# Will this change to a Trainium2 kernel pass its check?

The kernel runs 3 model parts in a row (vith, minicpm2, bitnet) on the 8 cores of one Trainium2 chip. It is written with Tile and Bass and kept as a source tree under src/, which a build step joins into one file. The check builds it, runs it in the instruction-level simulator with the race detector on, and compares the outputs with a reference. The source before the change passes.

## The change

~~~diff
--- a/src/bitnet/plan.py
+++ b/src/bitnet/plan.py
@@ -16,14 +16,14 @@
     Load("b_wu", "bitnet_w_up", "(p k) n -> p k n"),
 ]
 def plan(a):
-    a.buf("b_kn", (P, PAIRS // 4, 4, c.HD), BF16, "v_qkv", "m_ffnB")
-    a.buf("b_kT", (P, PAIRS, PAST), BF16, "m_qkvB", "b_attn")
+    a.buf("b_kn", (P, PAIRS // 4, 4, c.HD), BF16, "v_ffnA", "m_ffnB")
+    a.buf("b_kT", (P, PAIRS, PAST), BF16, "m_ffnA2", "b_attn")
     a.buf("b_vn", (PAST, PAIRS, c.HD), BF16, "m_qkvB", "b_attn")
     a.buf("b_wqkv", (P, c.TILES, Q_OWN + 2 * KV_OWN), BF16, "m_qkvA", "b_qkv")
     a.buf("b_wo", (P, c.TILES, Q_OWN), BF16, "m_ffnA", "b_out")
     a.buf("b_wg", (P, c.TILES, FF_OWN), BF16, "m_ffnB2", "b_ffn")
     a.buf("b_wu", (P, c.TILES, FF_OWN), BF16, "b_attn", "b_ffn")
-    a.buf("b_wd", (c.FF_P, CORES, c.FF_TILES, Q_OWN), BF16, "b_attn", "end")
+    a.buf("b_wd", (c.FF_P, CORES, c.FF_TILES, Q_OWN), BF16, "b_out", "end")
     a.buf("b_rope", (P, P), BF16, "start", "b_attn")
     a.buf("b_gm", (c.T, Q_OWN), BF16, "start", "b_out")
     a.buf("b_rms", (P, c.T), F32, "b_out", "b_ffn")
--- a/src/minicpm2/plan.py
+++ b/src/minicpm2/plan.py
@@ -21,8 +21,8 @@
     a.buf("m_cs", (P, 2, 2, c.T), BF16, "start", "m_qkvB")
     a.buf("m_perm", (P, P), BF16, "start", "m_qkvB")
     a.buf("m_sign", (P, 3), F32, "start", "v_attn")
-    a.buf("m_wqkv", (P, c.TILES, Q + 2 * K), BF16, "v_qkv", "m_qkvB")
-    a.buf("m_wo", (MIX_P, MIX_TILES, c.D), BF16, "v_qkv", "m_ffnA2")
+    a.buf("m_wqkv", (P, c.TILES, Q + 2 * K), BF16, "v_out", "m_qkvB")
+    a.buf("m_wo", (MIX_P, MIX_TILES, c.D), BF16, "v_out", "m_ffnA2")
     for i in range(2):
         a.buf(f"m_mixT{i}", (MIX_P, MIX_TILES, P), BF16, "m_qkvA", "m_ffnA2")
     a.buf("m_sum", (P, CORES, c.TILES, GROUPS[0].mine), BF16, "m_qkvA", "m_ffnA2")
@@ -35,7 +35,7 @@
     a.buf("m_part", (P, CORES, c.TILES, GROUPS[0].mine), BF16, "m_ffnA", "b_out")
     for g in GROUPS:
         n, (arrive, attn, out, ffn, leave) = g.mine, PHASES[g.name]
-        a.buf(f"m_x{g.name}", (P, c.TILES, n), BF16, arrive, "b_out")
+        a.buf(f"m_x{g.name}", (P, c.TILES, n), BF16, arrive, "m_ffnB")
         a.buf(f"m_h{g.name}", (P, c.TILES, n), BF16, arrive, attn)
         a.buf(f"m_mix{g.name}", (P, g.chunks, c.COLS), BF16, attn, out)
         a.buf(f"m_x1{g.name}", (P, c.TILES, n), F32, out, leave)
--- a/src/schedule.py
+++ b/src/schedule.py
@@ -76,79 +76,79 @@
     small = chain(*(call(v_norm_in.turn_own_rows, k, g) for g in (A, B)), m_rope.make(k), call(b_rope.make, k))
     run(weave(v_qkv.run(k, B), *spread(small, 2)))
 WINDOWS = [
-    900, *[430] * 7,
-    *[350] * 3, *[300] * 4,
-    *[400] * 3, *[280] * 4, *[350] * 5,
-    800, *[500] * 3, 900, 900, *[500] * 4, 0,
+    650, 650, *[480] * 6, *[450] * 3,
+    *[350] * 3, *[400] * 5,
+    *[450] * 3, *[240] * 8, *[300] * 6,
+    1400, 500, 500, 900, 900, *[550] * 4, 0,
 ]
 def load_later(k, stream):
     issue = lambda loads: lambda: stream.issue(loads)
-    hidden, values, down = (lambda f=f: f(k, stream) for f in (m_plan.load_hidden, b_cache.load_values, b_plan.load_down))
-    first, b = (hidden, issue(m_plan.DOWN_LOADS)), b_plan.LOADS
+    keys, hidden, values, down = (
+        lambda f=f: f(k, stream) for f in (b_cache.load_keys, m_plan.load_hidden, b_cache.load_values, b_plan.load_down)
+    )
+    first, b = (issue(m_plan.LOADS), issue(m_plan.OUT_LOADS), hidden, keys, issue(m_plan.DOWN_LOADS)), b_plan.LOADS
     stream.later(WINDOWS, *first, issue(b[:3]), values, issue(b[3:4]), issue(b[4:5]), issue(b[5:]), down)
 def warm(k, n):
     for _ in range(n):
         keep_warm(k, 1)
         yield
 def vith_middle(k, stream):
-    b_cache.load_keys(k, stream)
-    stream.issue(m_plan.LOADS + m_plan.OUT_LOADS)
     load_later(k, stream)
     run(weave(v_attention.run(k), *spread(warm(k, 4), 1, times=4)))
-    stream.window()
     run(v_ffn.fold_bias(k))
-    run(v_out_proj.project(k, A))
+    run(weave(v_out_proj.project(k, A), *spread(stream.windows(2), 1, times=2)))
     run(weave(v_out_proj.normalize(k, A), *spread(v_out_proj.project(k, B), 1)))
-    run(weave(v_out_proj.normalize(k, B), *spread(warm(k, 8), 1, times=3, count=3)))
+    run(weave(v_out_proj.normalize(k, B), *spread(warm(k, 6), 1, times=3, count=2)))
 def vith_to_minicpm2(k, stream):
     scale = m_qkv.scale_weights(k)
-    run(weave(v_ffn.run(k, A), *spread(stream.windows(7), 2, times=7), *spread(scale, 1, times=6, count=2)))
+    run(weave(v_ffn.run(k, A), *spread(stream.windows(6), 3, times=6), *spread(scale, 1, times=6, count=2)))
     first = chain(call(v_handover.finish, k, A), m_norm_in.run(k, A))
-    run(weave(v_ffn.run(k, B), (5, first, 2), (6, first, 1), (7, first, 0)))
+    script = [*spread(stream.windows(3), 3, times=3), (5, first, 2), (6, first, 1), (7, first, 0)]
+    run(weave(v_ffn.run(k, B), *script))
     run(weave(m_qkv.heads(k, A), *spread(stream.windows(3), 3, times=3)))
     v_handover.finish(k, B)
     second = m_norm_in.run(k, B)
     run(limit(second, 1))
     first = m_out_proj.project(k, A, 0)
-    script = [(1, second, 1), (2, second, 0), *spread(stream.windows(4), 4, times=4), *spread(first, 5, times=4)]
+    script = [(1, second, 1), (2, second, 0), *spread(stream.windows(5), 4, times=5), *spread(first, 5, times=4)]
     run(weave(m_attention.run(k, A), *spread(warm(k, 3), 2, times=3), *script))
 def minicpm2(k, stream):
     run(m_out_proj.project(k, A, 1))
-    run(weave(m_qkv.heads(k, B), *spread(stream.windows(3), 4, times=3)))
-    k.keys = b_cache.turn_keys(k)
-    run(limit(k.keys, 5))
+    run(weave(m_qkv.heads(k, B), *spread(stream.windows(3), 3, times=3)))
     norms, ffn = m_out_proj.normalize(k, A), m_ffn.run(k, A)
     m_out_proj.finish(k, A)
     run(limit(norms, 1))
-    script = [(1, norms, 1), (2, norms, 0), *spread(ffn, 3, times=6), *spread(stream.windows(4), 5, times=4)]
+    script = [(1, norms, 1), (2, norms, 0), *spread(ffn, 4, times=5), *spread(stream.windows(8), 1, times=8)]
     run(weave(m_attention.run(k, B), *script))
-    loads, scale = stream.windows(5), b_qkv.scale_weights(k)
-    run(weave(ffn, *spread(loads, 1, times=5), *spread(scale, 1, times=7, count=3)))
+    loads, scale = stream.windows(6), b_qkv.scale_weights(k)
+    run(weave(ffn, *spread(loads, 1, times=6), *spread(scale, 1, times=7, count=3)))
     m_ffn.send(k, A)
+    k.keys = b_cache.turn_keys(k)
     run(*(m_out_proj.project(k, B, t) for t in B.range), limit(k.keys, 6))
 def minicpm2_to_bitnet(k, stream):
-    run(b_norm_in.run(k))
+    rows = chain(*(v_handover.turn_rows(k, g) for g in (A, B)))
+    run(weave(b_norm_in.run(k), *spread(rows, 1, times=2, count=2)))
     run(m_handover.turn_rows(k, A))
     b_norm_in.send_rows(k)
+    run(k.keys)
     m_out_proj.finish(k, B)
-    run(weave(m_out_proj.normalize(k, B), *spread(k.keys, 1, times=2, count=2)), stream.windows(1))
+    run(m_out_proj.normalize(k, B))
     b_norm_in.in_order(k)
+    run(stream.windows(1))
     b_qkv.run(k)
     b_qkv.send(k)
+    v_handover.send_rows(k)
+    m_handover.send_rows(k, A)
     ffn = m_ffn.run(k, B)
-    run(weave(limit(ffn, 4), *spread(stream.windows(3), 2, times=3)))
-    rows = chain(*(v_handover.turn_rows(k, g) for g in (A, B)))
+    run(weave(limit(ffn, 3), *spread(stream.windows(2), 2, times=2)))
     b_attention.turn_heads(k)
-    gpsimd_behind(k, k.buf("b_cols")[:, 0, :])
-    m_handover.send_rows(k, A)
     run(weave(b_attention.attend(k), *spread(stream.windows(2), 1, times=2)))
     b_attention.send(k)
+    v_handover.store(k)
     m_handover.store(k, A)
-    run(weave(limit(ffn, 3), *spread(stream.windows(4), 1, times=4)), rows)
-    v_handover.send_rows(k)
+    run(weave(limit(ffn, 4), *spread(stream.windows(4), 1, times=4)))
     b_out_proj.project(k)
     b_out_proj.send(k)
-    v_handover.store(k)
     run(ffn)
     m_ffn.send(k, B)
 def bitnet(k, stream):
--- a/src/vith/plan.py
+++ b/src/vith/plan.py
@@ -50,7 +50,7 @@
         a.buf(f"v_x1{g.name}", (P, c.TILES, n), F32, "v_out", after)
         a.buf(f"v_h2{g.name}", (P, c.TILES, n), BF16, "v_out", ffn)
         down.plan(a, c, g, ffn, ffn)
-        a.buf(f"v_rows{g.name}", (n, c.D), BF16, "b_out", "b_ffn")
+        a.buf(f"v_rows{g.name}", (n, c.D), BF16, "m_ffnB", "b_attn")
 def w_up(k):
     return k.buf("v_hidden")[:, 0, :].rearrange("p (k n) -> p k n", k=c.TILES)
 def w_down(k):
~~~

## Review

The change moves tile lifetimes, load order and window counts in src/schedule.py and three plan.py files. Which files does src/ hold, so that the placement and stream code can be opened?

~~~text
$ wc -l src/*
    1 src/NAME
   89 src/bitnet/attention.py
   21 src/bitnet/cache.py
   13 src/bitnet/config.py
   51 src/bitnet/ffn.py
   31 src/bitnet/norm_in.py
   41 src/bitnet/out_proj.py
   51 src/bitnet/plan.py
   29 src/bitnet/qkv.py
   22 src/bitnet/rope.py
  206 src/build.py
   68 src/common/arena.py
   31 src/common/banks.py
   20 src/common/consts.py
   14 src/common/dims.py
   37 src/common/down.py
   73 src/common/exchange.py
   28 src/common/groups.py
   19 src/common/kernel.py
   19 src/common/layer.py
   24 src/common/matmul.py
   57 src/common/norms.py
    3 src/common/order.py
   10 src/common/output.py
   14 src/common/pipeline.py
   21 src/common/residual.py
   26 src/common/root.py
   63 src/common/softmax.py
   84 src/common/stream.py
   20 src/common/transpose.py
   32 src/common/vectors.py
   29 src/common/weave.py
   30 src/main.py
   17 src/minicpm2/attention.py
    6 src/minicpm2/config.py
   33 src/minicpm2/ffn.py
   13 src/minicpm2/handover.py
    9 src/minicpm2/norm_in.py
   26 src/minicpm2/out_proj.py
   49 src/minicpm2/plan.py
   41 src/minicpm2/qkv.py
   40 src/minicpm2/rope.py
  167 src/schedule.py
   23 src/vith/attention.py
    2 src/vith/config.py
   34 src/vith/ffn.py
   18 src/vith/handover.py
   60 src/vith/norm_in.py
   15 src/vith/out_proj.py
   60 src/vith/plan.py
   28 src/vith/qkv.py
 1918 total
~~~

The listing shows 51 files, among them src/common/arena.py with 68 lines and src/common/stream.py with 84. How does arena.py place a buffer from its two phase names, and what links tiles that share bytes?

~~~text
$ cat -n src/common/arena.py | sed -n '1,68p'
1	import random
2	from dataclasses import dataclass
3	from src.common.dims import P, size
4	LIMIT = 184 * 1024
5	GRAIN = 64
6	ORDERS = 600
7	@dataclass
8	class Buffer:
9	    name: str
10	    shape: tuple
11	    dtype: object
12	    first: int
13	    last: int
14	    over: str = ""
15	    offset: int = -1
16	    held: int = -1
17	    @property
18	    def bytes(self):
19	        n = size(self.dtype)
20	        for d in self.shape[1:]:
21	            n *= d
22	        return -(-n // GRAIN) * GRAIN
23	    def meets(self, other):
24	        return self.first <= max(other.last, other.held) and other.first <= max(self.last, self.held)
25	def fit(order):
26	    done, offsets = [], {}
27	    for b in order:
28	        at = 0
29	        for o in sorted((o for o in done if o.meets(b)), key=lambda o: offsets[o.name]):
30	            if offsets[o.name] - at >= b.bytes:
31	                break
32	            at = max(at, offsets[o.name] + o.bytes)
33	        offsets[b.name] = at
34	        done.append(b)
35	    return offsets
36	class Arena:
37	    def __init__(self, stages):
38	        self.at = {s: i for i, s in enumerate(stages)}
39	        self.buffers, self.tiles, self.pool = {}, {}, None
40	    def buf(self, name, shape, dtype, first, last, over=""):
41	        assert name not in self.buffers and shape[0] <= P, name
42	        b = self.buffers[name] = Buffer(name, tuple(shape), dtype, self.at[first], self.at[last], over)
43	        if over:
44	            base = self.buffers[over]
45	            assert max(base.last, base.held) < b.first and b.bytes <= base.bytes, name
46	            base.held = b.last
47	    def solve(self):
48	        rng, best = random.Random(1), None
49	        for n in range(ORDERS):
50	            noise = {b.name: 1 + (0.6 * rng.random() if n else 0) for b in self.buffers.values()}
51	            order = sorted((b for b in self.buffers.values() if not b.over), key=lambda b: (-b.bytes * noise[b.name], b.first, b.name))
52	            offsets = fit(order)
53	            peak = max(offsets[b.name] + b.bytes for b in order)
54	            if best is None or peak < best[0]:
55	                best = (peak, offsets)
56	            if peak <= LIMIT:
57	                break
58	        self.peak = best[0]
59	        assert self.peak <= LIMIT, f"SBUF plan needs {self.peak} bytes"
60	        for b in self.buffers.values():
61	            b.offset = best[1][b.over or b.name]
62	    def open(self, pool):
63	        self.pool = pool
64	    def tile(self, name):
65	        if name not in self.tiles:
66	            b = self.buffers[name]
67	            self.tiles[name] = self.pool.tile(list(b.shape), b.dtype, name=name, tag=name, offset=b.offset)
68	        return self.tiles[name]
~~~

The listing gave the file sizes alone. How does src/schedule.py before the change order phases, loads and windows?

~~~text
$ cat -n src/schedule.py | sed -n '1,80p'
1	from src.bitnet import attention as b_attention
2	from src.bitnet import cache as b_cache
3	from src.bitnet import ffn as b_ffn
4	from src.bitnet import norm_in as b_norm_in
5	from src.bitnet import out_proj as b_out_proj
6	from src.bitnet import plan as b_plan
7	from src.bitnet import qkv as b_qkv
8	from src.bitnet import rope as b_rope
9	from src.common import consts, vectors
10	from src.common.exchange import Wire
11	from src.common.groups import A, B
12	from src.common.matmul import keep_warm
13	from src.common.order import gpsimd_behind
14	from src.common.pipeline import Pipeline
15	from src.common.stream import Stream
16	from src.common.weave import call, chain, limit, run, spread, weave
17	from src.minicpm2 import attention as m_attention
18	from src.minicpm2 import ffn as m_ffn
19	from src.minicpm2 import handover as m_handover
20	from src.minicpm2 import norm_in as m_norm_in
21	from src.minicpm2 import out_proj as m_out_proj
22	from src.minicpm2 import plan as m_plan
23	from src.minicpm2 import qkv as m_qkv
24	from src.minicpm2 import rope as m_rope
25	from src.minicpm2.config import C as M
26	from src.vith import attention as v_attention
27	from src.vith import ffn as v_ffn
28	from src.vith import handover as v_handover
29	from src.vith import norm_in as v_norm_in
30	from src.vith import out_proj as v_out_proj
31	from src.vith import plan as v_plan
32	from src.vith import qkv as v_qkv
33	from src.vith.config import C as V
34	PHASES = [
35	    "start", "v_qkv", "v_attn", "v_out", "v_ffnA", "v_ffnB",
36	    "m_qkvA", "m_qkvB", "m_ffnA", "m_ffnA2", "m_ffnB", "m_ffnB2", "b_qkv", "b_attn", "b_out", "b_ffn", "end",
37	]
38	DRAM = {"y0": (V.T, V.D), "y1": (M.T, M.D)}
39	SENDS = 25
40	def program(k, stack):
41	    stream, k.pipeline = Stream(k), Pipeline(k)
42	    vith_start(k, stream)
43	    k.wire = Wire(k, stack, SENDS, DRAM)
44	    vith_middle(k, stream)
45	    vith_to_minicpm2(k, stream)
46	    minicpm2(k, stream)
47	    minicpm2_to_bitnet(k, stream)
48	    bitnet(k, stream)
49	def vith_start(k, stream):
50	    pid = k.nc.gpsimd.partition_id()
51	    v_norm_in.load(k)
52	    v_norm_in.load_gains(k)
53	    stream.issue(v_plan.QKV_LOADS)
54	    v_norm_in.load_bias(k)
55	    vectors.load(k)
56	    m_rope.load(k)
57	    b_rope.load(k)
58	    b_out_proj.load_gain(k)
59	    stream.issue(v_plan.LOADS)
60	    v_plan.load_hidden(k, stream)
61	    consts.make(k)
62	    v_norm_in.load_own_rows(k, pid)
63	    stats = [v_norm_in.statistics(k, t) for t in A.range]
64	    for t, (low, r) in zip(A.range, stats):
65	        v_norm_in.apply(k, t, low, r)
66	    stats = [v_norm_in.statistics(k, t) for t in B.range[:1]]
67	    keep_warm(k, 12)
68	    v_norm_in.prepare(k)
69	    run(v_norm_in.turn(k, A, 1))
70	    stats += [v_norm_in.statistics(k, t) for t in B.range[1:]]
71	    for t, (low, r) in zip(B.range, stats):
72	        v_norm_in.apply(k, t, low, r)
73	    vectors.turn(k)
74	    v_qkv.prepare(k)
75	    run(weave(v_qkv.run(k, A), *spread(v_norm_in.turn(k, B, 0), 3, count=3)))
76	    small = chain(*(call(v_norm_in.turn_own_rows, k, g) for g in (A, B)), m_rope.make(k), call(b_rope.make, k))
77	    run(weave(v_qkv.run(k, B), *spread(small, 2)))
78	WINDOWS = [
79	    900, *[430] * 7,
80	    *[350] * 3, *[300] * 4,
~~~

What stands in src/schedule.py from line 81 on, where the change reorders steps?

~~~text
$ cat -n src/schedule.py | sed -n '81,160p'
81	    *[400] * 3, *[280] * 4, *[350] * 5,
82	    800, *[500] * 3, 900, 900, *[500] * 4, 0,
83	]
84	def load_later(k, stream):
85	    issue = lambda loads: lambda: stream.issue(loads)
86	    hidden, values, down = (lambda f=f: f(k, stream) for f in (m_plan.load_hidden, b_cache.load_values, b_plan.load_down))
87	    first, b = (hidden, issue(m_plan.DOWN_LOADS)), b_plan.LOADS
88	    stream.later(WINDOWS, *first, issue(b[:3]), values, issue(b[3:4]), issue(b[4:5]), issue(b[5:]), down)
89	def warm(k, n):
90	    for _ in range(n):
91	        keep_warm(k, 1)
92	        yield
93	def vith_middle(k, stream):
94	    b_cache.load_keys(k, stream)
95	    stream.issue(m_plan.LOADS + m_plan.OUT_LOADS)
96	    load_later(k, stream)
97	    run(weave(v_attention.run(k), *spread(warm(k, 4), 1, times=4)))
98	    stream.window()
99	    run(v_ffn.fold_bias(k))
100	    run(v_out_proj.project(k, A))
101	    run(weave(v_out_proj.normalize(k, A), *spread(v_out_proj.project(k, B), 1)))
102	    run(weave(v_out_proj.normalize(k, B), *spread(warm(k, 8), 1, times=3, count=3)))
103	def vith_to_minicpm2(k, stream):
104	    scale = m_qkv.scale_weights(k)
105	    run(weave(v_ffn.run(k, A), *spread(stream.windows(7), 2, times=7), *spread(scale, 1, times=6, count=2)))
106	    first = chain(call(v_handover.finish, k, A), m_norm_in.run(k, A))
107	    run(weave(v_ffn.run(k, B), (5, first, 2), (6, first, 1), (7, first, 0)))
108	    run(weave(m_qkv.heads(k, A), *spread(stream.windows(3), 3, times=3)))
109	    v_handover.finish(k, B)
110	    second = m_norm_in.run(k, B)
111	    run(limit(second, 1))
112	    first = m_out_proj.project(k, A, 0)
113	    script = [(1, second, 1), (2, second, 0), *spread(stream.windows(4), 4, times=4), *spread(first, 5, times=4)]
114	    run(weave(m_attention.run(k, A), *spread(warm(k, 3), 2, times=3), *script))
115	def minicpm2(k, stream):
116	    run(m_out_proj.project(k, A, 1))
117	    run(weave(m_qkv.heads(k, B), *spread(stream.windows(3), 4, times=3)))
118	    k.keys = b_cache.turn_keys(k)
119	    run(limit(k.keys, 5))
120	    norms, ffn = m_out_proj.normalize(k, A), m_ffn.run(k, A)
121	    m_out_proj.finish(k, A)
122	    run(limit(norms, 1))
123	    script = [(1, norms, 1), (2, norms, 0), *spread(ffn, 3, times=6), *spread(stream.windows(4), 5, times=4)]
124	    run(weave(m_attention.run(k, B), *script))
125	    loads, scale = stream.windows(5), b_qkv.scale_weights(k)
126	    run(weave(ffn, *spread(loads, 1, times=5), *spread(scale, 1, times=7, count=3)))
127	    m_ffn.send(k, A)
128	    run(*(m_out_proj.project(k, B, t) for t in B.range), limit(k.keys, 6))
129	def minicpm2_to_bitnet(k, stream):
130	    run(b_norm_in.run(k))
131	    run(m_handover.turn_rows(k, A))
132	    b_norm_in.send_rows(k)
133	    m_out_proj.finish(k, B)
134	    run(weave(m_out_proj.normalize(k, B), *spread(k.keys, 1, times=2, count=2)), stream.windows(1))
135	    b_norm_in.in_order(k)
136	    b_qkv.run(k)
137	    b_qkv.send(k)
138	    ffn = m_ffn.run(k, B)
139	    run(weave(limit(ffn, 4), *spread(stream.windows(3), 2, times=3)))
140	    rows = chain(*(v_handover.turn_rows(k, g) for g in (A, B)))
141	    b_attention.turn_heads(k)
142	    gpsimd_behind(k, k.buf("b_cols")[:, 0, :])
143	    m_handover.send_rows(k, A)
144	    run(weave(b_attention.attend(k), *spread(stream.windows(2), 1, times=2)))
145	    b_attention.send(k)
146	    m_handover.store(k, A)
147	    run(weave(limit(ffn, 3), *spread(stream.windows(4), 1, times=4)), rows)
148	    v_handover.send_rows(k)
149	    b_out_proj.project(k)
150	    b_out_proj.send(k)
151	    v_handover.store(k)
152	    run(ffn)
153	    m_ffn.send(k, B)
154	def bitnet(k, stream):
155	    b_out_proj.turn(k)
156	    run(stream.windows(1))
157	    b_out_proj.inverse_rms(k)
158	    for half in b_ffn.HALVES:
159	        b_ffn.up(k, half)
160	        b_ffn.send(k, half)
~~~

The listing named src/common/stream.py. How does the stream issue loads per window?

~~~text
$ cat -n src/common/stream.py | sed -n '1,80p'
1	from dataclasses import dataclass
2	from src.common.dims import P, size
3	RING = 8
4	FULL = (RING, 512 * 1024)
5	WINDOW = (6, 160 * 1024)
6	@dataclass
7	class Load:
8	    buf: str
9	    src: str
10	    layout: str = "(k p) n -> p k n"
11	    p: int = P
12	    cols: tuple = ()
13	class Stream:
14	    def __init__(self, k):
15	        self.k, self.n, self.at = k, 0, 0
16	        self.depth, self.piece = FULL
17	        self.sems = [k.tc.alloc_semaphore(f"stream{i}") for i in range(RING)]
18	        self.gate, self.open = k.tc.alloc_semaphore("gate"), 0
19	        self.todo, self.sizes, self.left = [], None, 0
20	    def later(self, kbs, *loads):
21	        self.depth, self.piece = WINDOW
22	        self.todo, self.sizes, self.next = list(loads), [kb * 1024 for kb in kbs], 0
23	        self.left = self.sizes[0]
24	    def window(self, n=1):
25	        for _ in range(n):
26	            with self.k.tc.tile_critical(name=f"window{self.open}", done={}):
27	                self.k.nc.tensor.nop().then_inc(self.gate, 1)
28	            self.open += 1
29	        while self.todo and self.next + (self.left <= 0) < self.open:
30	            self.todo.pop(0)()
31	    def windows(self, times):
32	        for _ in range(times):
33	            self.window()
34	            yield
35	    def fill(self, tile, copies):
36	        pieces = [(self._window_of(d), d, s) for dst, src in copies for d, s in split(dst, src, self.piece)]
37	        sync, self.n, opened = self.k.nc.sync, self.n + 1, 0
38	        sems = [self.sems[(self.at + i) % self.depth] for i in range(min(self.depth, len(pieces)))]
39	        self.at += len(pieces)
40	        done = {(s, 16 * len(range(j, len(pieces), self.depth))): [tile[:]] for j, s in enumerate(sems)}
41	        with self.k.tc.tile_critical(name=f"load{self.n}", done=done):
42	            for i, (window, dst, src) in enumerate(pieces):
43	                sem, turn = sems[i % self.depth], i // self.depth
44	                if turn:
45	                    sync.wait_ge(sem, 16 * turn)
46	                if window > opened:
47	                    sync.wait_ge(self.gate, window)
48	                    opened = window
49	                sync.dma_start(out=dst, in_=src).then_inc(sem, 16)
50	    def _window_of(self, dst):
51	        if self.sizes is None:
52	            return 0
53	        while self.left <= 0 and self.next + 1 < len(self.sizes):
54	            self.next += 1
55	            self.left += self.sizes[self.next]
56	        self.left -= total(dst)
57	        return self.next + 1
58	    def issue(self, loads):
59	        for buf in dict.fromkeys(load.buf for load in loads):
60	            tile, copies = self.k.buf(buf), []
61	            for load in (x for x in loads if x.buf == buf):
62	                src = self.k.ins[load.src].rearrange(load.layout, p=load.p)
63	                a, b = load.cols or (0, src.shape[2])
64	                copies.append((tile[: load.p, :, a:b], src))
65	            self.fill(tile, copies)
66	def total(v):
67	    n = size(v.dtype)
68	    for d in v.shape:
69	        n *= d
70	    return n
71	def split(dst, src, most):
72	    k, n = dst.shape[1], -(-total(dst) // most)
73	    step = max(1, k // n)
74	    whole = [(dst[:, i : min(i + step, k)], src[:, i : min(i + step, k)]) for i in range(0, k, step)]
75	    parts = -(-n // k)
76	    if parts == 1 or len(dst.shape) != 3:
77	        return whole
78	    wide = -(-dst.shape[2] // parts)
79	    return [(d[:, :, a : a + wide], s[:, :, a : a + wide]) for d, s in whole for a in range(0, dst.shape[2], wide)]
80	def burst(k, name, tile, copies, engine):
~~~

arena.py places by phases and gives every tile its own tag with an explicit offset; Stream takes gate counts from window sizes and fills on nc.sync. The listing showed src/bitnet/plan.py with 51 lines. What are the bitnet buffers with their phases, and what do load_down and LOADS cover?

~~~text
$ cat -n src/bitnet/plan.py | sed -n '1,51p'
1	from src.bitnet.config import C as c
2	from src.bitnet.config import FF_LAST, FF_OWN, IN_TILES, KV, KV_OWN, PAIRS, PAST, Q_OWN, SEQ
3	from src.common.dims import BF16, CORES, F32, OWN, P
4	from src.common.stream import Load
5	ALL = ("core_a", "core_b", "hbm")
6	SHARDS = {f"bitnet_{n}": (None, ALL) for n in ("w_q", "w_k", "w_v", "w_o", "w_gate", "w_up", "w_down")}
7	SHARDS |= {f"bitnet_{n}": (ALL, None, None, None) for n in ("k_past", "v_past")}
8	SHARDS["bitnet_g_m"] = (ALL,)
9	VECTORS = [("bitnet_g_a", c.TILES, P)]
10	LOADS = [
11	    Load("b_wqkv", "bitnet_w_q", cols=(0, Q_OWN)),
12	    Load("b_wqkv", "bitnet_w_k", cols=(Q_OWN, Q_OWN + KV_OWN)),
13	    Load("b_wqkv", "bitnet_w_v", cols=(Q_OWN + KV_OWN, Q_OWN + 2 * KV_OWN)),
14	    Load("b_wo", "bitnet_w_o"),
15	    Load("b_wg", "bitnet_w_gate", "(p k) n -> p k n"),
16	    Load("b_wu", "bitnet_w_up", "(p k) n -> p k n"),
17	]
18	def plan(a):
19	    a.buf("b_kn", (P, PAIRS // 4, 4, c.HD), BF16, "v_qkv", "m_ffnB")
20	    a.buf("b_kT", (P, PAIRS, PAST), BF16, "m_qkvB", "b_attn")
21	    a.buf("b_vn", (PAST, PAIRS, c.HD), BF16, "m_qkvB", "b_attn")
22	    a.buf("b_wqkv", (P, c.TILES, Q_OWN + 2 * KV_OWN), BF16, "m_qkvA", "b_qkv")
23	    a.buf("b_wo", (P, c.TILES, Q_OWN), BF16, "m_ffnA", "b_out")
24	    a.buf("b_wg", (P, c.TILES, FF_OWN), BF16, "m_ffnB2", "b_ffn")
25	    a.buf("b_wu", (P, c.TILES, FF_OWN), BF16, "b_attn", "b_ffn")
26	    a.buf("b_wd", (c.FF_P, CORES, c.FF_TILES, Q_OWN), BF16, "b_attn", "end")
27	    a.buf("b_rope", (P, P), BF16, "start", "b_attn")
28	    a.buf("b_gm", (c.T, Q_OWN), BF16, "start", "b_out")
29	    a.buf("b_rms", (P, c.T), F32, "b_out", "b_ffn")
30	    a.buf("b_rms_diag", (c.T, c.T), F32, "b_out", "b_ffn")
31	    a.buf("b_cs_row", (2, P), BF16, "start", "v_attn")
32	    a.buf("b_cs", (P, 2), F32, "start", "v_attn")
33	    a.buf("b_h", (P, IN_TILES, OWN), BF16, "m_ffnB", "b_qkv")
34	    a.buf("b_hT", (P, IN_TILES, c.T), BF16, "m_ffnB", "b_qkv")
35	    a.buf("b_qkv", (c.T, Q_OWN + 2 * KV_OWN), BF16, "m_ffnB", "b_attn")
36	    a.buf("b_cols", (P, c.HEADS + 2 * KV, SEQ), BF16, "b_attn", "b_attn")
37	    a.buf("b_turned", (P, c.HEADS + KV, SEQ), BF16, "b_attn", "b_attn")
38	    a.buf("b_mix", (P, c.HEADS, SEQ), BF16, "b_attn", "b_out")
39	    a.buf("b_mixT", (P, c.HEADS, c.T), BF16, "b_out", "b_out")
40	    a.buf("b_x1", (c.T, Q_OWN), F32, "b_out", "end")
41	    a.buf("b_x1h", (c.T, Q_OWN), BF16, "b_out", "b_ffn")
42	    a.buf("b_ssq", (c.T, 1), F32, "b_out", "b_ffn")
43	    a.buf("b_h2T", (P, c.TILES, c.T), BF16, "b_out", "b_ffn")
44	    a.buf("b_hid", (c.FF_P, c.FF_TILES, c.T), BF16, "b_ffn", "end")
45	    a.buf("b_y2", (c.T, Q_OWN), BF16, "end", "end")
46	def load_down(k, stream):
47	    tile, full = k.buf("b_wd"), c.FF_P * (c.FF_TILES - 1)
48	    rows = k.ins["bitnet_w_down"].rearrange("(r l) n -> r l n", r=CORES)
49	    copies = [(tile[:, :, f, :], rows[:, f * c.FF_P : (f + 1) * c.FF_P, :].rearrange("r p n -> p r n")) for f in range(c.FF_TILES - 1)]
50	    copies.append((tile[:FF_LAST, :, c.FF_TILES - 1, :], rows[:, full:, :].rearrange("r p n -> p r n")))
51	    stream.fill(tile, copies)
~~~

The listing showed src/minicpm2/plan.py with 49 lines. What are the minicpm2 buffers with their phases, and what does load_hidden fill?

~~~text
$ cat -n src/minicpm2/plan.py | sed -n '1,49p'
1	from src.common import down
2	from src.common.dims import BF16, CHUNKS, CORES, F32, P
3	from src.common.groups import GROUPS
4	from src.common.stream import Load
5	from src.minicpm2.config import C as c
6	from src.minicpm2.config import K, MIX_P, MIX_TILES, Q, TURNED
7	ALL = ("core_a", "core_b", "hbm")
8	SHARDS = {f"minicpm2_{n}": (None, ALL) for n in ("w_q", "w_k", "w_v", "w_gate", "w_up")}
9	SHARDS |= {f"minicpm2_{n}": (ALL, None) for n in ("w_o", "w_down")}
10	VECTORS = [("minicpm2_g_a", c.TILES, P), ("minicpm2_g_m", c.TILES, P)]
11	LOADS = [
12	    Load("m_wqkv", "minicpm2_w_q", cols=(0, Q)),
13	    Load("m_wqkv", "minicpm2_w_k", cols=(Q, Q + K)),
14	    Load("m_wqkv", "minicpm2_w_v", cols=(Q + K, Q + 2 * K)),
15	]
16	OUT_LOADS = [Load("m_wo", "minicpm2_w_o", p=MIX_P)]
17	DOWN_LOADS = [Load("m_wdown", "minicpm2_w_down", p=c.FF_P)]
18	PHASES = {"A": ("v_ffnB", "m_qkvA", "m_qkvB", "m_ffnA", "m_ffnB"), "B": ("m_qkvA", "m_qkvB", "m_ffnA2", "b_attn", "b_out")}
19	def plan(a):
20	    a.buf("m_cs_rows", (P, 2, CHUNKS, TURNED), BF16, "start", "v_attn")
21	    a.buf("m_cs", (P, 2, 2, c.T), BF16, "start", "m_qkvB")
22	    a.buf("m_perm", (P, P), BF16, "start", "m_qkvB")
23	    a.buf("m_sign", (P, 3), F32, "start", "v_attn")
24	    a.buf("m_wqkv", (P, c.TILES, Q + 2 * K), BF16, "v_qkv", "m_qkvB")
25	    a.buf("m_wo", (MIX_P, MIX_TILES, c.D), BF16, "v_qkv", "m_ffnA2")
26	    for i in range(2):
27	        a.buf(f"m_mixT{i}", (MIX_P, MIX_TILES, P), BF16, "m_qkvA", "m_ffnA2")
28	    a.buf("m_sum", (P, CORES, c.TILES, GROUPS[0].mine), BF16, "m_qkvA", "m_ffnA2")
29	    a.buf("m_wgu", (P, 2, c.TILES, c.FF_TILES * c.FF_P), BF16, "v_out", "b_attn")
30	    a.buf("m_wdown", (c.FF_P, c.FF_TILES, c.D), BF16, "v_ffnA", "b_out")
31	    a.buf("m_qA", (P, c.T), BF16, "m_qkvA", "m_qkvB")
32	    a.buf("m_qB", (c.HD, c.T), BF16, "m_qkvA", "m_qkvB")
33	    a.buf("m_kk", (P, c.T), BF16, "m_qkvA", "m_qkvB")
34	    a.buf("m_v", (P, CHUNKS, c.HD), BF16, "m_qkvA", "m_qkvB")
35	    a.buf("m_part", (P, CORES, c.TILES, GROUPS[0].mine), BF16, "m_ffnA", "b_out")
36	    for g in GROUPS:
37	        n, (arrive, attn, out, ffn, leave) = g.mine, PHASES[g.name]
38	        a.buf(f"m_x{g.name}", (P, c.TILES, n), BF16, arrive, "b_out")
39	        a.buf(f"m_h{g.name}", (P, c.TILES, n), BF16, arrive, attn)
40	        a.buf(f"m_mix{g.name}", (P, g.chunks, c.COLS), BF16, attn, out)
41	        a.buf(f"m_x1{g.name}", (P, c.TILES, n), F32, out, leave)
42	        a.buf(f"m_h2{g.name}", (P, c.TILES, n), BF16, out, ffn)
43	        down.plan(a, c, g, *{"A": ("m_ffnA", "m_ffnA"), "B": ("m_ffnB2", "b_out")}[g.name])
44	        a.buf(f"m_y{g.name}", (P, c.TILES, n), BF16, leave, "b_ffn")
45	        a.buf(f"m_rows{g.name}", (n, c.D + (1024 if g is GROUPS[0] else 0)), BF16, leave, "b_ffn")
46	def load_hidden(k, stream):
47	    tile = k.buf("m_wgu")
48	    copies = [(tile[:, i], k.ins[n].rearrange("(k p) n -> p k n", p=P)) for i, n in enumerate(("minicpm2_w_gate", "minicpm2_w_up"))]
49	    stream.fill(tile, copies)
~~~

The change moves load_keys into the windowed loads and turn_keys later. What does src/bitnet/cache.py do in load_keys, load_values and turn_keys?

~~~text
$ cat -n src/bitnet/cache.py | sed -n '1,21p'
1	from src.bitnet.config import PAIRS, PAST
2	from src.common.dims import BF16, P
3	RUN = 4
4	PART = PAST // RUN
5	def load_keys(k, stream):
6	    tile = k.buf("b_kn")
7	    src = k.ins["bitnet_k_past"].rearrange("b h s e -> (b h s) e").rearrange("(g p i) e -> p g i e", p=P, i=RUN)
8	    stream.fill(tile, [(tile[:], src)])
9	def load_values(k, stream):
10	    tile = k.buf("b_vn")
11	    src = k.ins["bitnet_v_past"].rearrange("b h (c i) e -> i c (b h) e", i=RUN)
12	    stream.fill(tile, [(tile[i * PART : (i + 1) * PART, :, :], src[i]) for i in range(RUN)])
13	def turn_keys(k):
14	    kn, kT = k.buf("b_kn"), k.buf("b_kT")
15	    for g in range(PAIRS // RUN):
16	        ps = k.bank("sc", (P, RUN, P), BF16)
17	        for i in range(RUN):
18	            k.nc.tensor.transpose(ps[:, i, :], kn[:, g, i, :], k.buf("ident")[:])
19	        out = kT[:, g * RUN : (g + 1) * RUN, :].rearrange("e a (i c) -> e i a c", i=RUN)
20	        k.copy(out, ps.rearrange("e i (a c) -> e i a c", a=RUN))
21	        yield
~~~

load_keys fills b_kn, turn_keys reads it. Which numeric constants does the layer constructor of minicpm2 define for D, FF, HD and T?

~~~text
$ grep -rnE 'Config\(|Layer\(|^C = |^[A-Z_, ]+ = |mine|FF_TILES =|FF_P =|return (self|-\()|scale_weights' src
src/minicpm2/config.py:2:C = Layer("minicpm2", T=512, D=1536, HEADS=3, HD=64, FF_P=120, FF_TILES=4, EPS=1e-6, SCALE=0.125, Y_SCALE=0.194)
src/minicpm2/config.py:3:TURNED = 32
src/minicpm2/config.py:4:Q, K = C.COLS, C.HD
src/minicpm2/config.py:5:IN_TILES = 10
src/minicpm2/config.py:6:MIX_P, MIX_TILES = 96, Q // 96
src/minicpm2/norm_in.py:8:    begun = k.wire.begin(tiles(box(k, f"{g.name}0", CORES, n, g.mine), x))
src/minicpm2/plan.py:7:ALL = ("core_a", "core_b", "hbm")
src/minicpm2/plan.py:8:SHARDS = {f"minicpm2_{n}": (None, ALL) for n in ("w_q", "w_k", "w_v", "w_gate", "w_up")}
src/minicpm2/plan.py:10:VECTORS = [("minicpm2_g_a", c.TILES, P), ("minicpm2_g_m", c.TILES, P)]
src/minicpm2/plan.py:11:LOADS = [
src/minicpm2/plan.py:16:OUT_LOADS = [Load("m_wo", "minicpm2_w_o", p=MIX_P)]
src/minicpm2/plan.py:17:DOWN_LOADS = [Load("m_wdown", "minicpm2_w_down", p=c.FF_P)]
src/minicpm2/plan.py:18:PHASES = {"A": ("v_ffnB", "m_qkvA", "m_qkvB", "m_ffnA", "m_ffnB"), "B": ("m_qkvA", "m_qkvB", "m_ffnA2", "b_attn", "b_out")}
src/minicpm2/plan.py:28:    a.buf("m_sum", (P, CORES, c.TILES, GROUPS[0].mine), BF16, "m_qkvA", "m_ffnA2")
src/minicpm2/plan.py:35:    a.buf("m_part", (P, CORES, c.TILES, GROUPS[0].mine), BF16, "m_ffnA", "b_out")
src/minicpm2/plan.py:37:        n, (arrive, attn, out, ffn, leave) = g.mine, PHASES[g.name]
src/minicpm2/ffn.py:8:    nc, h, w = k.nc, box(k, f"{g.name}0", CORES, c.TILES, g.mine), k.buf("m_wgu")
src/minicpm2/ffn.py:33:    return box(k, "A1", CORES, c.TILES, g.mine)
src/minicpm2/out_proj.py:18:        scatter_tiles(k, box(k, f"{g.name}1", CORES, c.TILES, g.mine), part[:])
src/minicpm2/out_proj.py:20:    acc = down.folded(k, box(k, f"{g.name}1", CORES, c.TILES, g.mine))
src/minicpm2/out_proj.py:24:    k.nc.vector.tensor_mul(h2, x1, norms.over_tokens(vectors.cols(k, "minicpm2_g_m"), g.mine))
src/minicpm2/out_proj.py:25:    begun = k.wire.begin(tiles(box(k, f"{g.name}0", CORES, c.TILES, g.mine), h2))
src/minicpm2/qkv.py:10:def scale_weights(k):
src/minicpm2/qkv.py:16:    return in_order(box(k, f"{g.name}0", CORES, n, g.mine), m % n, g)
src/schedule.py:34:PHASES = [
src/schedule.py:38:DRAM = {"y0": (V.T, V.D), "y1": (M.T, M.D)}
src/schedule.py:39:SENDS = 25
src/schedule.py:78:WINDOWS = [
src/schedule.py:104:    scale = m_qkv.scale_weights(k)
src/schedule.py:125:    loads, scale = stream.windows(5), b_qkv.scale_weights(k)
src/common/down.py:34:    tiles, mine = recv.shape[2], recv.shape[3]
src/common/down.py:35:    acc = k.bank("ac", (P, tiles, mine))
src/common/layer.py:16:        return self.D // 128
src/common/layer.py:19:        return self.HEADS * self.HD
src/common/arena.py:4:LIMIT = 184 * 1024
src/common/arena.py:5:GRAIN = 64
src/common/arena.py:6:ORDERS = 600
src/common/arena.py:22:        return -(-n // GRAIN) * GRAIN
src/common/arena.py:24:        return self.first <= max(other.last, other.held) and other.first <= max(self.last, self.held)
src/common/arena.py:68:        return self.tiles[name]
(127 lines in all)
~~~

For the load sizes, what does src/bitnet/config.py give?

~~~text
$ cat -n src/bitnet/config.py | sed -n '1,13p'
1	from src.common.dims import CORES
2	from src.common.layer import Layer
3	C = Layer("bitnet", T=96, D=2560, HEADS=20, HD=128, FF_P=128, FF_TILES=4, EPS=1e-6, SCALE=0.088388348)
4	IN_TILES = 12
5	KV = 5
6	GROUP = C.HEADS // KV
7	SEQ = C.T // CORES
8	PAST = 128
9	PAIRS = SEQ * KV
10	Q_OWN, KV_OWN = C.D // CORES, KV * C.HD // CORES
11	FF_OWN = 3456 // CORES
12	FF_LAST = FF_OWN - 3 * C.FF_P
13	SENDERS = C.T // 16
~~~

src/schedule.py limits the group B feed-forward to 3 then 4 steps instead of 4 then 3. In src/minicpm2/ffn.py, which step reads m_wgu last, and where do m_part and m_wdown come in?

~~~text
$ cat -n src/minicpm2/ffn.py | sed -n '1,33p'
1	from src.common import down, norms
2	from src.common.dims import ACT, ALU, CORES, F32, P
3	from src.common.exchange import box, scatter_tiles
4	from src.common.groups import by_owner
5	from src.common.matmul import accumulate
6	from src.minicpm2.config import C as c
7	def up(k, g):
8	    nc, h, w = k.nc, box(k, f"{g.name}0", CORES, c.TILES, g.mine), k.buf("m_wgu")
9	    both = k.scratch((P, g.tokens), F32, "norm_both", 2)
10	    for f in range(c.FF_TILES):
11	        cols = slice(f * c.FF_P, (f + 1) * c.FF_P)
12	        gate, rise = (k.bank("mm", (c.FF_P, g.tokens)) for _ in range(2))
13	        accumulate(nc, gate, [(w[:, 0, m, cols], by_owner(h, m)) for m in range(c.TILES)])
14	        if f == 0:
15	            r = norms.rows_of(k, g)
16	            nc.vector.scalar_tensor_tensor(both[:], r, 0.5, r, ALU.mult, ALU.mult)
17	        pair = k.scratch((P, 2, g.tokens), F32, "row32", 3)
18	        t, s = pair[: c.FF_P, 0, :], pair[: c.FF_P, 1, :]
19	        nc.vector.tensor_mul(t, gate, r[: c.FF_P, :])
20	        nc.scalar.activation(t, t, ACT.Tanh, scale=0.5)
21	        nc.vector.tensor_mul(s, gate, both[: c.FF_P, :])
22	        nc.vector.scalar_tensor_tensor(s, t, 1.0, s, ALU.add, ALU.mult)
23	        yield
24	        accumulate(nc, rise, [(w[:, 1, m, cols], by_owner(h, m)) for m in range(c.TILES)])
25	        nc.vector.tensor_mul(down.hidden(k, c, g, f), s, rise)
26	        yield
27	def run(k, g):
28	    yield from up(k, g)
29	    yield from down.project(k, c, g, k.buf("m_wdown"), k.buf("m_wdown"), k.buf("m_part"))
30	def send(k, g):
31	    scatter_tiles(k, arrived(k, g), k.buf("m_part")[:])
32	def arrived(k, g):
33	    return box(k, "A1", CORES, c.TILES, g.mine)
~~~

Group B up() makes 8 steps and 3+4 leaves step 8, reading m_wgu, for the last run(ffn). Other placed tiles fill gaps too. Which phases do the boxes, constants and vectors receive in src/main.py?

~~~text
$ grep -rnE . src/main.py
1:from contextlib import ExitStack
2:from src import schedule
3:from src.bitnet import plan as b_plan
4:from src.common import consts, exchange, vectors
5:from src.common.arena import Arena
6:from src.common.banks import Banks
7:from src.common.kernel import Kernel
8:from src.minicpm2 import plan as m_plan
9:from src.vith import plan as v_plan
10:def input_shard_spec():
11:    return {**v_plan.SHARDS, **m_plan.SHARDS, **b_plan.SHARDS}
12:def make_plan():
13:    arena = Arena(schedule.PHASES)
14:    consts.plan(arena, schedule.PHASES[0], schedule.PHASES[-1])
15:    vectors.plan(arena, schedule.PHASES[0], schedule.PHASES[-1])
16:    vectors.declare([*v_plan.VECTORS, *m_plan.VECTORS, *b_plan.VECTORS])
17:    exchange.plan(arena, schedule.PHASES[0], schedule.PHASES[-1])
18:    v_plan.plan(arena)
19:    m_plan.plan(arena)
20:    b_plan.plan(arena)
21:    arena.solve()
22:    return arena
23:def tile_stack_vith_minicpm2_bitnet_kernel(tc, ins, outs):
24:    arena = make_plan()
25:    with ExitStack() as stack:
26:        arena.open(stack.enter_context(tc.tile_pool(name="arena", bufs=1)))
27:        small = stack.enter_context(tc.tile_pool(name="small", bufs=2))
28:        banks = Banks(tc, stack)
29:        stack.enter_context(tc.manual_schedule())
30:        schedule.program(Kernel(tc, ins, outs, arena, banks, small), stack)
~~~

src/main.py uses manual_schedule and one arena pool. Final offsets stay uncomputed. Does a late m_wgu read meet a b_out tile on its bytes?

## Verdict

1. The change starts b_wd in b_out instead of b_attn, shortens b_kn, m_x, m_wqkv and m_wo, and moves v_rows and the loads.
2. Windows: the 46 sizes match 46 window steps through bitnet's one. The loads before b_wd total 18016 KB; windows 1 to 41 total 17850, 1 to 42 total 18400. b_wd is therefore issued at window 42, after the first step of limit(ffn, 4).
3. m_ffn.up has 4 x 2 = 8 steps. Before window 42, 3 + 1 = 4 have run; steps 5 to 8 still read m_wgu, whose planned life ends in b_attn. Step 8 runs in the last run(ffn), behind b_out_proj.project.
4. Before, b_wd and m_wgu met in b_attn, so Arena.fit kept them apart. Now nothing in arena.py does. If the two share bytes, the first write of b_wd waits until m_wgu, written earlier, has had its last use, which the kernel emits later: likely a cycle.
5. Closed: run(k.keys) ends b_kn before b_wg is issued.
6. Open: the real offsets (up to 600 orders, all but the first with noise). Step 4 weighs most: likely a shared range, hence a deadlock.

Forecast: deadlock.

## The check

~~~text
tile_stack_vith_minicpm2_bitnet.py: 49 modules, 1762 lines
E   concourse.bass_interp.DeadlockException: Deadlock detected!
E   Tile b_wd_4296 (needed by I-5833, InstRemoteWaitInc from src/common/stream.py:41) is waiting for a slot of tag 'b_wd' (without tag= or offset=, a tile's tag is its name) of pool 'arena' (bufs=1); live tiles on the bytes of that tag's free slots: m_wgu_1289.
E   If tiles on the same bytes must be live at the same time, give one of them other bytes, for example with offset= or a larger ring window.
Core 0 deadlocked waiting for tile slot b_wd_4296 (space=SB, bytes=2621440, tag=Some("b_wd_arena_95")) in I-5833
(cores stuck: [0]; every core's waits and its program are in check.log)
1 failed
~~~

## Finding the cause

The build refused the kernel as argued: b_wd waits for a slot whose bytes hold m_wgu. Steps 5 to 8 of the group B feed-forward stand behind window 42. Does the cycle go when all 8 steps run before that window?

The message names b_wd, asked for by the load section at src/common/stream.py:41, and m_wgu live on its bytes. The change moved b_wd from b_attn to b_out in src/bitnet/plan.py, so Arena.fit may give it the bytes of m_wgu, whose life is declared to end in b_attn. Yet load_down comes at window 42, the first of the four in weave(limit(ffn, 4), ...). By then 3 + 1 = 4 of the 8 steps of m_ffn.up for group B have been emitted; steps 5 to 8 read m_wgu later, step 8 even behind b_out_proj.project. The b_wd load must wait for reads that stand behind it. With the plans left as they are, the windows can be put behind step 8, that is the fifth step after the first three.

~~~diff
--- a/src/schedule.py
+++ b/src/schedule.py
@@ -146,7 +146,7 @@
     b_attention.send(k)
     v_handover.store(k)
     m_handover.store(k, A)
-    run(weave(limit(ffn, 4), *spread(stream.windows(4), 1, times=4)))
+    run(weave(limit(ffn, 5), *spread(stream.windows(4), 5, times=4)))
     b_out_proj.project(k)
     b_out_proj.send(k)
     run(ffn)
~~~

The build should no longer stop at b_wd, because the last m_wgu read is emitted before window 42 issues the load; the SBUF layout is unchanged and the number of windows stays 46. The check likely passes, with the b_wd load starting somewhat later.

~~~text
tile_stack_vith_minicpm2_bitnet.py: 49 modules, 1762 lines
Relative error of output 0 in the simulator: 3.502e-03
Relative error of output 1 in the simulator: 3.964e-03
Relative error of output 2 in the simulator: 6.576e-03
1 passed
~~~

## Why

The build stopped in Tile's scheduler: b_wd, requested by the load section at src/common/stream.py:41, waited for bytes on which m_wgu was live. The change starts b_wd in b_out in src/bitnet/plan.py, while m_wgu ends in b_attn, so Arena.fit could overlap them. Window 42 issued load_down after four of the eight steps of up for group B in src/minicpm2/ffn.py, and later steps still read m_wgu. Running all eight before that window, with the plans left as changed, passed. The runs do not isolate which lifetime edit produced the shared offsets, nor try b_wd back in b_attn.

In these runs, issuing b_wd ahead of remaining m_wgu reads failed where the two shared bytes; the build held where their declared phases met and so kept them apart, and where those reads were emitted first.

Read before the verdict: src/common/arena.py:1-68, src/schedule.py:1-80, src/schedule.py:81-160, src/common/stream.py:1-80, src/bitnet/plan.py:1-51, src/minicpm2/plan.py:1-49, src/bitnet/cache.py:1-21, src/bitnet/config.py:1-13, src/minicpm2/ffn.py:1-33.
